# Will this change to a Trainium2 kernel pass its check?

The kernel runs 3 model parts in a row (gpt2xl, stablelm, starcoder3) on the 8 cores of one Trainium2 chip. It is written with Tile and Bass and kept as a source tree under src/, which a build step joins into one file. The check builds it, runs it in the instruction-level simulator with the race detector on, and compares the outputs with a reference. The source before the change passes.

## The change

~~~diff
--- a/src/chain.py
+++ b/src/chain.py
@@ -11,30 +11,36 @@
 FIRST, SECOND = CHUNKS
 def run(p):
     k, s, small, heads, att = p.k, p.scoped, p.small, p.heads, p.att
-    hT, vec = p.norm1.hT, p.small.first
-    own_h = p.shared.columns(FIRST, hT[0])
+    h, vec = p.norm1.columns, p.small.first
+    own_h = p.shared.columns(FIRST, p.norm1.hT)
     yield Lock(True)
-    swap = p.swap[0].exchange(side=False, more=p.shared.moves()).open()
-    p.prepare_first()
-    yield from s("qkv0", qkv.project_qk(k, FIRST, att, hT[0], heads, vec))
-    yield from s("qkv0", qkv.project_v(k, FIRST, att.v, hT[0], heads, small.value_bias))
+    p.shared.exchange.open()
+    p.shared.masks.build()
+    yield from s("qkv0", qkv.project_qk(k, FIRST, att, h, heads, vec))
+    maxima = attend.Maxima(k, heads)
+    for tile in FIRST.tiles:
+        yield from s("max0", maxima.scores(tile))
+    yield from s("qkv0", qkv.project_v(k, FIRST, att.v, h, heads, small.value_bias))
     yield from s("own0", p.shared.project(FIRST, own_h, att.shared, vec))
     yield from s("own1", p.shared.project(SECOND, p.norm1.own, att.shared, vec))
+    p.shared.exchange.send()
     yield Urgent(True)
-    yield from s("max0", attend.Maxima(k, heads).run(FIRST.tiles))
+    swap = p.swap[0].exchange().open()
+    p.pad_swaps()
+    for _ in FIRST.tiles:
+        yield from s("max0", maxima.turn())
     yield from s("mix0", attend.Mix(k, FIRST, heads, p.swap[0].sources()).run())
     p.wait_swap0 = swap.send()
     yield Lock(False)
     k.stream.issue(*p.wo.loads()[2:], after=p.wait_swap0)
+    yield Mark("swap0")
+    yield from s("own0", p.shared.attend(FIRST, p.swap[0].shared[HD:PARTS, :]))
     yield Urgent(False)
-    yield Mark("swap0")
-    yield from pause(EXCHANGE)
-    yield from s("own0", p.shared.attend(FIRST, p.swap[0].shared[HD:PARTS, :]))
+    yield from pause(0.4 * EXCHANGE)
     yield Urgent(True)
     yield from s("proj0", project(k, FIRST, p.wo, p.swap[0], p.own[0]))
     yield Mark("proj0")
-    p.small.flip()
-    p.small.rows3.rotation()
+    p.small.groups.flip()
     yield from urgent(s("ln2_0", p.norm2[0].run(p.own[0].x1, small.groups)))
     p.mlp = [mlp.Mlp(k, c, p.w, n, p.small.later) for c, n in zip(CHUNKS, p.norm2)]
     yield Mark("norm0")
--- a/src/common/exchange.py
+++ b/src/common/exchange.py
@@ -15,13 +15,13 @@
 def scatter(out, src, pattern, **sizes):
     return Move("rearrange", out, src, pattern, **sizes)
 class Exchange:
-    def __init__(self, k, moves, side=False, behind=()):
-        self.k, self.side, self.groups = k, side, [list(g) for g in (moves, behind) if g]
+    def __init__(self, k, moves, stream=None, behind=()):
+        self.k, self.stream, self.groups = k, stream, [list(g) for g in (moves, behind) if g]
     def add(self, behind):
         self.groups.append(list(behind))
     def open(self):
         outs = [m.out for g in self.groups for m in g]
-        self.block = self.k.tc.collective(replica_groups=GROUPS, shared_outs=outs, sems=len(self.groups), stream="side" if self.side else None)
+        self.block = self.k.tc.collective(replica_groups=GROUPS, shared_outs=outs, sems=len(self.groups), stream=self.stream)
         self.cc = self.block.__enter__()
         self.totals, self.left = [0] * len(self.groups), [(i, m) for i, g in enumerate(self.groups) for m in g]
         return self
@@ -40,6 +40,6 @@
     def send(self):
         self.push(len(self.left))
         return self.close()
-def exchange(k, moves, side=False):
-    return Exchange(k, moves, side).open().send()
+def exchange(k, moves, stream=None):
+    return Exchange(k, moves, stream).open().send()
 
--- a/src/common/sums.py
+++ b/src/common/sums.py
@@ -2,14 +2,14 @@
 from src.common.types import BF16, CORES, PARTS
 from src.common.weave import Lock, Until, pe
 class PartSum:
-    def __init__(self, k, name, groups, turns, width, side=False):
-        self.k, self.groups, self.turns, self.width, self.side = k, groups, turns, width, side
+    def __init__(self, k, name, groups, turns, width, stream=None):
+        self.k, self.groups, self.turns, self.width, self.stream = k, groups, turns, width, stream
         self.parts = k.arena.tile(name, [PARTS, CORES, width], BF16)
         self.exchange, self.follow, self.mark = None, [], None
     def turn_done(self, part, t):
         if t == self.turns - 2:
             yield Lock(True)
-            self.exchange = Exchange(self.k, self._moves(part), self.side, behind=self.follow).open()
+            self.exchange = Exchange(self.k, self._moves(part), self.stream, behind=self.follow).open()
             self.exchange.push(t + 1)
         elif t == self.turns - 1:
             self.exchange.push(1)
--- a/src/filler.py
+++ b/src/filler.py
@@ -9,26 +9,25 @@
 _, SECOND = CHUNKS
 def run(p):
     k, s, small, heads, att = p.k, p.scoped, p.small, p.heads, p.att
-    hT, vec = p.norm1.hT, p.small.first
+    h, vec = p.norm1.columns, p.small.first
     yield from pause(EXCHANGE)
-    p.norm1.order()
-    yield from s("qkv1", qkv.project_qk(k, SECOND, att, hT[1], heads, vec))
+    yield from s("qkv1", qkv.project_qk(k, SECOND, att, h, heads, vec))
     yield Until("swap0")
     p.prepare()
-    *down_loads, down_last = p.w.down_loads()
-    k.stream.issue(*p.w.up_loads(), down_last)
+    yield from s("order", p.norm1.order())
+    k.stream.issue(*p.w.up_loads(), *p.w.down_loads(), *p.small.later_loads())
     maxima, (t2, t3, t4, t5) = attend.Maxima(k, heads), SECOND.tiles
     yield from s("max1", maxima.run((t2, t3)))
     yield Until("proj0")
-    yield from s("qkv1", qkv.project_v(k, SECOND, att.v, hT[1], heads, small.value_bias))
+    yield from s("qkv1", qkv.project_v(k, SECOND, att.v, h, heads, small.value_bias))
     yield from s("max1", maxima.run((t4, t5)))
-    p.w.scale_bias()
     p.w2 = load2.Weights(k)
     yield Until("norm0")
-    k.stream.issue(*down_loads, after=p.norm2[0].wait)
+    p.small.flip_later()
+    p.w.scale_bias()
     yield from s("mix1", attend.Mix(k, SECOND, heads, p.swap[1].sources()).run())
     yield Lock(True)
-    wait = p.swap[1].exchange(side=True).open().send()
+    wait = p.swap[1].exchange("side").open().send()
     yield Lock(False)
     k.stream.issue(*p.w2.in_loads(), after=wait)
     yield Mark("swap1")
--- a/src/gpt2xl/attend.py
+++ b/src/gpt2xl/attend.py
@@ -3,7 +3,7 @@
 from src.gpt2xl.config import HD, OWN_HEADS, SCALE
 class Maxima:
     def __init__(self, k, heads):
-        self.k, self.heads, self.high = k, heads, {}
+        self.k, self.heads, self.high, self.waiting = k, heads, {}, []
     def scores(self, i):
         k, nc, c, heads = self.k, self.k.nc, self.k.consts, self.heads
         n, at = (i + 1) * PARTS, slice(i * PARTS, (i + 1) * PARTS)
@@ -17,12 +17,14 @@
                     nc.tensor.matmul(ps[:, b - a - PARTS : b - a], c.ident[:], c.mask_qk[:], start=False, stop=True)
                 nc.vector.tensor_reduce(high[:, h, piece : piece + 1], ps[:, : b - a], axis=ROW, op=ALU.max)
                 yield pe(b - a) + (b == n) * pe(PARTS), 0.6 * (b - a)
-        self.low = k.arena.tile("low", [PARTS, 32], BF16)
+        low = k.arena.tile("low", [PARTS, 32], BF16)
         pieces = (n - 1) // WIDE + 1
-        nc.vector.memset(self.low[:, OWN_HEADS:32], 0.0)
-        nc.vector.tensor_reduce(self.low[:, 0:OWN_HEADS], high[:, :, 0:pieces], axis=ROW, op=ALU.max, negate=True)
-    def turn(self, i, low):
+        nc.vector.memset(low[:, OWN_HEADS:32], 0.0)
+        nc.vector.tensor_reduce(low[:, 0:OWN_HEADS], high[:, :, 0:pieces], axis=ROW, op=ALU.max, negate=True)
+        self.waiting.append((i, low))
+    def turn(self):
         k, nc, heads = self.k, self.k.nc, self.heads
+        i, low = self.waiting.pop(0)
         ps = k.arena.flip()
         nc.tensor.transpose(ps[0:32, 0:PARTS], low[:], k.consts.ident[:])
         for h in range(OWN_HEADS):
@@ -33,14 +35,12 @@
                 nc.scalar.copy(out, ps[0:32, 0:PARTS])
         yield pe(PARTS), 0
     def run(self, tiles):
-        before = None
         for i in tiles:
             yield from self.scores(i)
-            if before:
-                yield from self.turn(*before)
-            before = (i, self.low)
+            if len(self.waiting) > 1:
+                yield from self.turn()
         yield 0, 1200
-        yield from self.turn(*before)
+        yield from self.turn()
 class Mix:
     def __init__(self, k, chunk, heads, send):
         self.k, self.chunk, self.heads, self.send = k, chunk, heads, send
--- a/src/gpt2xl/finish.py
+++ b/src/gpt2xl/finish.py
@@ -5,7 +5,7 @@
 class Finish:
     def __init__(self, k, chunk, own):
         self.k, self.chunk, self.own, self.every = k, chunk, own, {}
-        self.sum = PartSum(k, chunk.name("parts"), chunk.groups, chunk.turns, chunk.width, side=chunk.index == 1)
+        self.sum = PartSum(k, chunk.name("parts"), chunk.groups, chunk.turns, chunk.width, stream="side" if chunk.index else None)
         self.y = k.arena.tile(chunk.name("y0"), [PARTS, chunk.width], BF16)
     def add(self, piece=0):
         yield from self.sum.add(self.y, self.own.x1, COL, piece)
--- a/src/gpt2xl/ln1.py
+++ b/src/gpt2xl/ln1.py
@@ -13,7 +13,8 @@
         self.k, tile = k, k.arena.tile
         self.x = [tile("x", [PARTS, D], BF16) for _ in FIRST.tiles] + [tile("x_own1", [SECOND.n, D], BF16)]
         self.rows = []
-        self.hT = [tile(c.name("hT"), [PARTS, KT, c.tokens], BF16) for c in CHUNKS]
+        self.hT = tile("hT0", [PARTS, KT, FIRST.tokens], BF16)
+        self.hT1 = tile("hT1", [PARTS, KT, SECOND.tokens], BF16)
         self.own = tile("h1_own", [PARTS, KT, SECOND.n], BF16)
         self.every = tile("h1_every", [PARTS, CORES, KT, SECOND.n], BF16)
     def loads(self):
@@ -22,7 +23,7 @@
         own = x[ds(self.k.rank * SECOND.n + SECOND.start, SECOND.n), :]
         return out, Load([self.x[2]], [(self.x[2][:], own)])
     def prepare(self):
-        for t in (self.hT[0], self.own):
+        for t in (self.hT, self.own):
             self.k.nc.gpsimd.memset(t[LAST:PARTS, KT - 1, :], 0.0)
     def _stats(self, x, mv):
         v = self.k.nc.vector
@@ -73,7 +74,7 @@
                     nc.tensor.transpose(view[: rows_of(kt), i, j * PARTS : (j + 1) * PARTS], self.rows[j][:, kt * PARTS : kt * PARTS + rows_of(kt)], k.consts.ident[:])
             for i, kt in enumerate(kts):
                 r = slice(0, rows_of(kt))
-                gain, bias, out = vec.col("g_a", kt, r), vec.col("b_a", kt, r), self.hT[0][r, kt, :]
+                gain, bias, out = vec.col("g_a", kt, r), vec.col("b_a", kt, r), self.hT[r, kt, :]
                 if kt % 2:
                     nc.vector.tensor_scalar(out, view[r, i, :], gain, bias, op0=ALU.mult, op1=ALU.add)
                 else:
@@ -88,10 +89,15 @@
         temp = k.arena.tile("ln1_temp", [PARTS, full, n], F32)
         scale_shift(k, self.own[:, 0:full, :], view[:, 0:full, :], vec.cols("g_a", full), vec.cols("b_a", full), temp[:])
         nc.vector.tensor_scalar(self.own[low, full, :], view[low, full, :], vec.col("g_a", full, low), vec.col("b_a", full, low), op0=ALU.mult, op1=ALU.add)
-        self.wait = exchange(k, [gather(self.every[:].rearrange("p r k n -> p r (k n)"), self.own[:].rearrange("p k n -> p (k n)"), "R p f -> S p R f")], side=True)
+        self.wait = exchange(k, [gather(self.every[:].rearrange("p r k n -> p r (k n)"), self.own[:].rearrange("p k n -> p (k n)"), "R p f -> S p R f")], "side")
     def order(self):
-        out = self.hT[1][:].rearrange("p k (r n) -> p r k n", r=CORES)
-        half = CORES // 2
-        for r in (slice(0, half), slice(half, CORES)):
-            self.k.nc.vector.tensor_copy(out[:, r], self.every[:, r])
+        out, few = self.hT1[:].rearrange("p k (r n) -> p r k n", r=CORES), 2
+        for a in range(0, CORES, few):
+            self.k.nc.vector.tensor_copy(out[:, a : a + few], self.every[:, a : a + few])
+            yield 0, 1500
+    def columns(self, chunk, kt, tile=None):
+        if tile is None:
+            return self.every[:, :, kt, :] if chunk is SECOND else self.hT[:, kt, :]
+        at = tile * PARTS - chunk.start
+        return (self.hT1 if chunk is SECOND else self.hT)[:, kt, at : at + PARTS]
 
--- a/src/gpt2xl/plan.py
+++ b/src/gpt2xl/plan.py
@@ -17,7 +17,9 @@
         Item("ln1_temp", (KT - 1) * 64, F32, "ln1", "qkv0"),
         *[Item("ln1_" + n, w, F32, "ln1", "ln1", bufs=3) for n, w in (("bn", 24), ("mv", 3), ("newton", 4))],
         Item("ln1_sums", 2, F32, "ln1", "ln1"),
+        Item("hT0", KT * 256, BF16, "ln1", "qkv0"),
         Item("h1_every", KT * 512, BF16, "ln1", "qkv1"),
+        Item("hT1", KT * 512, BF16, "qkv0", "qkv1"),
         Item("h1_own", KT * 64, BF16, "ln1", "qkv1"),
         *[Item(n, KT * PARTS, BF16, "ln1", "qkv1") for n in ("w_q", "w_k", "w_qk")],
         *[Item(n, KT * OWN_COLS, BF16, "ln1", "qkv1") for n in ("w_v", "w_shared")],
@@ -56,7 +58,6 @@
     x1_from, h2_from = ("up0", "up0") if c.index else (proj, norm)
     rows = [
         ("avg", PARTS, F32, "ln1", norm), ("xg_own", c.width, BF16, "ln1", proj), ("x1", c.width, F32, x1_from, end),
-        ("hT", KT * c.tokens, BF16, "ln1", "qkv0" if c.index == 0 else "qkv1"),
         ("send_pair", CORES * n, BF16, att, proj), ("send_third", CORES * n, BF16, att, proj),
         ("mix_pair", CORES * n, BF16, att, proj), ("mix_third", (CORES + 1) * n, BF16, att, proj),
         ("mix_shared", n, BF16, "ln1", proj), ("mask_own", c.tokens, BF16, "ln1", "att1"), ("own_keys", c.tokens, F32, "ln1", "ln1"),
--- a/src/gpt2xl/qkv.py
+++ b/src/gpt2xl/qkv.py
@@ -17,19 +17,18 @@
     def max_rows(self, h, count):
         first = 0 if h == 1 else HD
         return slice(first, first + count)
-def project_qk(k, chunk, w, hT, heads, vec):
+def project_qk(k, chunk, w, h, heads, vec):
     nc, n = k.nc, chunk.tokens
     q, key = heads.q, heads.k
     for weights, bias, low, high in ((w.q, "b_q", q[0][LOW], q[1][HIGH]), (w.key, "b_k", key[0][LOW], key[1][HIGH]), (w.third, "b_qk", q[2][LOW], key[2][LOW])):
         ps = k.arena.acc()
-        yield from product(k, ps[:, :n], [(weights[:, kt, :], hT[:, kt, :]) for kt in range(KT)])
+        yield from product(k, ps[:, :n], [(weights[:, kt, :], h(chunk, kt)) for kt in range(KT)])
         cols = slice(chunk.start, chunk.end)
         nc.vector.tensor_scalar(low[:, cols], ps[LOW, :n], vec.col(bias, 0, LOW), None, op0=ALU.add)
         nc.scalar.activation(high[:, cols], ps[HIGH, :n], ACT.Identity, bias=vec.col(bias, 0, HIGH))
-def project_v(k, chunk, w, hT, heads, bias, tiles=None):
-    for t in tiles or chunk.tiles:
-        at = t * PARTS - chunk.start
+def project_v(k, chunk, w, h, heads, bias):
+    for t in chunk.tiles:
         ps = k.arena.acc()
-        yield from product(k, ps[:, :OWN_COLS], [(hT[:, kt, at : at + PARTS], w[:, kt, :]) for kt in range(KT)])
+        yield from product(k, ps[:, :OWN_COLS], [(h(chunk, kt, t), w[:, kt, :]) for kt in range(KT)])
         k.nc.vector.tensor_tensor(heads.v[:, t, :, 0:HD], ps[:, :OWN_COLS].rearrange("p (h e) -> p h e", e=HD), bias[:], ALU.add)
 
--- a/src/gpt2xl/shared.py
+++ b/src/gpt2xl/shared.py
@@ -1,4 +1,4 @@
-from src.common.exchange import gather
+from src.common.exchange import Exchange, gather
 from src.common.matmul import product
 from src.common.types import ACT, ALU, BF16, CORES, F32, NEG, PARTS, ROW, WIDE, ds
 from src.common.weave import pe
@@ -37,9 +37,10 @@
         self.k = k
         tile = k.arena.tile
         self.masks = Masks(k)
+        self.q = [tile(c.name("own_q"), [HD, c.n], BF16) for c in CHUNKS]
         self.own = [tile(c.name("own_kv"), [PARTS, c.n], BF16) for c in CHUNKS]
-        self.q = [tile(c.name("own_q"), [HD, c.n], BF16) for c in CHUNKS]
         self.kv = [tile(c.name("all_kv"), [PARTS, CORES, c.n], BF16) for c in CHUNKS]
+        self.exchange = Exchange(k, [gather(kv[:], own[:], "R p n -> S p R n") for kv, own in zip(self.kv, self.own)], "keys")
         self.v = tile("shared_v", [PARTS, 6, HD], BF16)
     def columns(self, c, hT):
         out = self.k.arena.tile(c.name("own_h"), [PARTS, KT, c.n], BF16)
@@ -56,8 +57,6 @@
         ps = k.arena.acc()
         yield from product(k, ps[LOW, 0:n], [(w[:, kt, PARTS : PARTS + HD], h[:, kt, :]) for kt in range(KT)], 7)
         nc.vector.tensor_scalar(self.q[c.index][:], ps[LOW, 0:n], vec.col("b_q_shared", 0, LOW), None, op0=ALU.add)
-    def moves(self):
-        return [gather(kv[:], own[:], "R p n -> S p R n") for kv, own in zip(self.kv, self.own)]
     def attend(self, c, out):
         k, nc, n, i = self.k, self.k.nc, c.n, c.index
         ident = k.consts.ident
--- a/src/gpt2xl/swap.py
+++ b/src/gpt2xl/swap.py
@@ -17,13 +17,12 @@
         self.k.nc.gpsimd.memset(self.shared[0:1, :], 1.0)
     def sources(self):
         return [self.send_pair[:], self.send_third[:]]
-    def exchange(self, side, more=()):
+    def exchange(self, stream=None):
         return Exchange(self.k, [
             scatter(self.pair[:], self.send_pair[:], PATTERN),
             scatter(self.third[0:HD, 1 : CORES + 1, :], self.send_third[:], PATTERN),
             scatter(self.third[HD:PARTS, 0:CORES, :], self.send_third[:], PATTERN),
-            *more,
-        ], side)
+        ], stream)
     def operands(self, w):
         out = [(self.pair[:, r, :], w.pair[r // 4][:, r % 4, :]) for r in range(CORES)]
         out += [(self.third[:, 2 * j + 1, :], w.third[:, j, :]) for j in range(CORES // 2)]
--- a/src/program.py
+++ b/src/program.py
@@ -30,7 +30,7 @@
         k.stream.issue(own)
         self.att = load.Attention(k)
         self.own = [load.OwnRows(k, c) for c in CHUNKS]
-        k.stream.issue(*self.att.loads(), *small.later_loads(), *(o.load() for o in self.own))
+        k.stream.issue(*self.att.loads(), small.groups.load(), *(o.load() for o in self.own))
         norm.prepare()
         self.heads = qkv.Heads(k)
         k.consts.masks()
@@ -40,11 +40,10 @@
             norm.flip_first(small.first)
             norm.flip_own(small.first)
         self.wo = load.Out(k)
-        k.stream.issue(*self.wo.loads()[:2], after=norm.wait)
+        k.stream.issue(*self.wo.loads()[:2])
         self.shared = SharedHead(k)
         self.swap = [Swap(k, c) for c in CHUNKS]
-    def prepare_first(self):
-        self.shared.masks.build()
+    def pad_swaps(self):
         self.wo.pad()
         for s in self.swap:
             s.prepare()
--- a/src/small.py
+++ b/src/small.py
@@ -48,8 +48,9 @@
         flat = self.value_bias[:].rearrange("p h e -> p (h e)")
         return [self.first.load(), Load([self.value_bias], [(flat, own.partition_broadcast(PARTS))])]
     def later_loads(self):
-        return [self.groups.load(), self.later.load(), self.groups3.load(), self.rows3.load()]
-    def flip(self):
-        for part in (self.groups, self.later, self.groups3):
+        return [self.later.load(), self.groups3.load(), self.rows3.load()]
+    def flip_later(self):
+        for part in (self.later, self.groups3):
             part.flip()
+        self.rows3.rotation()
 
--- a/src/starcoder3/out.py
+++ b/src/starcoder3/out.py
@@ -26,7 +26,7 @@
         for c in range(4):
             cols = slice(c * OUT_COL, (c + 1) * OUT_COL)
             moves.append(gather(self.out[:, :, cols], self.y[c * SLOT : c * SLOT + B], "R p c -> S p R c"))
-        self.exchange = Exchange(k, moves, side=True)
+        self.exchange = Exchange(k, moves, "side")
     def write(self, queue):
         queue.dma_start(self.k.outs[2][:, :].rearrange("s (r c) -> s r c", r=CORES), self.out[:])
 def project(k, every, w, small, x, y):
~~~

## Review

The change moves the key exchange to a stream named keys, moves hT tiles in the plan and reorders lock, urgent and swap steps. Which files make up src/ and where do they lie?

~~~text
$ wc -l src/*
     1 src/NAME
    18 src/beside.py
   206 src/build.py
    66 src/chain.py
    51 src/common/arena.py
    25 src/common/consts.py
    44 src/common/exchange.py
    29 src/common/groups.py
    24 src/common/kernel.py
    21 src/common/matmul.py
    24 src/common/norms.py
     4 src/common/order.py
    21 src/common/stream.py
    30 src/common/sums.py
    16 src/common/types.py
    64 src/common/vectors.py
    69 src/common/weave.py
    51 src/filler.py
   101 src/gpt2xl/attend.py
    37 src/gpt2xl/config.py
    30 src/gpt2xl/finish.py
    96 src/gpt2xl/ln1.py
    93 src/gpt2xl/load.py
    32 src/gpt2xl/mlp.py
    72 src/gpt2xl/plan.py
    75 src/gpt2xl/project.py
    34 src/gpt2xl/qkv.py
   105 src/gpt2xl/shared.py
    30 src/gpt2xl/swap.py
    14 src/main.py
     5 src/phases.py
    63 src/program.py
     7 src/schedule.py
    54 src/small.py
    21 src/stablelm/config.py
    28 src/stablelm/finish.py
    41 src/stablelm/load.py
    48 src/stablelm/mlp.py
    61 src/stablelm/norm.py
    28 src/stablelm/plan.py
    85 src/starcoder3/attend.py
    34 src/starcoder3/cache.py
    35 src/starcoder3/config.py
    53 src/starcoder3/load.py
    48 src/starcoder3/norm.py
    39 src/starcoder3/out.py
    40 src/starcoder3/plan.py
    56 src/starcoder3/qkv.py
    53 src/tail.py
  2282 total
~~~

The list shows the sources, with the gpt2xl plan in src/gpt2xl/plan.py and the arena in src/common/arena.py. Which phases bound each tile of the gpt2xl plan?

~~~text
$ cat -n src/gpt2xl/plan.py | sed -n '1,72p'
1	from src.common.arena import Item
2	from src.common.types import BF16, CORES, F32, PARTS, WIDE
3	from src.gpt2xl.config import CHUNKS, COL, D, HD, KT, MAIN_KT, OWN_COLS, OWN_HEADS, T, UP, UP_TILES
4	def shared():
5	    out = [
6	        Item("ident", PARTS, BF16, "ln1", "end"),
7	        Item("mask_qk", PARTS, BF16, "ln1", "att1"),
8	        Item("mask_kq", PARTS, BF16, "ln1", "att1"),
9	        Item("vec_first_rows", PARTS, BF16, "ln1", "ln1"),
10	        Item("vec_first", 30, F32, "ln1", "qkv1"),
11	        Item("same32", PARTS, F32, "ln1", "qkv1"),
12	        Item("same64", PARTS, F32, "ln1", "qkv1"),
13	        Item("b_v", OWN_COLS, BF16, "ln1", "qkv1"),
14	        Item("x", D, BF16, "ln1", "ln1", bufs=2),
15	        Item("x_own1", D, BF16, "ln1", "ln1"),
16	        Item("ln1_n", D, BF16, "ln1", "qkv0", bufs=4),
17	        Item("ln1_temp", (KT - 1) * 64, F32, "ln1", "qkv0"),
18	        *[Item("ln1_" + n, w, F32, "ln1", "ln1", bufs=3) for n, w in (("bn", 24), ("mv", 3), ("newton", 4))],
19	        Item("ln1_sums", 2, F32, "ln1", "ln1"),
20	        Item("h1_every", KT * 512, BF16, "ln1", "qkv1"),
21	        Item("h1_own", KT * 64, BF16, "ln1", "qkv1"),
22	        *[Item(n, KT * PARTS, BF16, "ln1", "qkv1") for n in ("w_q", "w_k", "w_qk")],
23	        *[Item(n, KT * OWN_COLS, BF16, "ln1", "qkv1") for n in ("w_v", "w_shared")],
24	        *[Item("own_" + n, w, F32, "ln1", "qkv1") for n, w in (("ranks", 8), ("rank", 1), ("row", 1), ("step", 2))],
25	        Item("shared_v", 6 * HD, BF16, "qkv0", "att1"),
26	        Item("own_stats", 8, F32, "qkv1", "att1"),
27	        Item("own_p", 768, BF16, "qkv1", "att1"),
28	        Item("own_pt", 6 * HD, BF16, "qkv1", "att1"),
29	        Item("wo_pair0", 4 * D, BF16, "ln1", "proj1"),
30	        Item("wo_pair1", 4 * D, BF16, "ln1", "proj1"),
31	        Item("wo_third", CORES // 2 * D, BF16, "ln1", "proj1"),
32	        Item("wo_shared", D, BF16, "ln1", "proj1"),
33	        Item("w_up_tail", UP, BF16, "qkv0", "up1b"),
34	        Item("w_down_last", D, BF16, "qkv0", "down1b"),
35	        Item("v_ones", T // PARTS * OWN_HEADS * (HD + 2), BF16, "ln1", "att1"),
36	        Item("high", 2 * OWN_HEADS, F32, "qkv1", "att1", bufs=3),
37	        Item("low", 32, BF16, "qkv1", "att1", bufs=3),
38	        Item("prob", WIDE, BF16, "qkv1", "att1", bufs=4),
39	        Item("rec", OWN_HEADS, F32, "qkv1", "att1", bufs=4),
40	        Item("mix_rows", OWN_HEADS * HD, BF16, "qkv1", "att1", bufs=4),
41	        Item("ln2_m", 2, F32, "proj0", "down0", bufs=2),
42	        Item("ln2_bn", 12, F32, "proj0", "down0", bufs=2),
43	        Item("ln2", 4, F32, "proj0", "down0", bufs=2),
44	        Item("ln2_newton", 4, F32, "proj0", "down0", bufs=2),
45	        Item("ln2_rows", 2 * COL, BF16, "proj0", "down0"),
46	        Item("ln2_temp", MAIN_KT * 32, F32, "proj0", "down0"),
47	        Item("ln2_tail_temp", PARTS, F32, "proj0", "down0"),
48	    ]
49	    out += [Item(f"w_up{b}", 4 * UP, BF16, "qkv0", "up1b") for b in range(3)]
50	    out += [Item(f"w_down{i}", 2 * D, BF16, "qkv0", "down1b") for i in range(3)]
51	    return out + [Item(f"{n}{h}", T, BF16, "ln1", "att1") for n in "qk" for h in range(OWN_HEADS)]
52	LIVES = (("qkv1", "proj0", "att1", "up0", "down0", "up1"), ("att1", "proj1", "down0", "up1", "down1b", "out3"))
53	def of_chunk(c, att, proj, norm, up, down, end):
54	    n = c.n
55	    last_up = "up1b" if c.index else up
56	    x1_from, h2_from = ("up0", "up0") if c.index else (proj, norm)
57	    rows = [
58	        ("avg", PARTS, F32, "ln1", norm), ("xg_own", c.width, BF16, "ln1", proj), ("x1", c.width, F32, x1_from, end),
59	        ("hT", KT * c.tokens, BF16, "ln1", "qkv0" if c.index == 0 else "qkv1"),
60	        ("send_pair", CORES * n, BF16, att, proj), ("send_third", CORES * n, BF16, att, proj),
61	        ("mix_pair", CORES * n, BF16, att, proj), ("mix_third", (CORES + 1) * n, BF16, att, proj),
62	        ("mix_shared", n, BF16, "ln1", proj), ("mask_own", c.tokens, BF16, "ln1", "att1"), ("own_keys", c.tokens, F32, "ln1", "ln1"),
63	        ("own_query", 1, F32, "ln1", "ln1"), ("own_kv", n, BF16, "qkv0", "att1"), ("own_q", n, BF16, "qkv0", "att1"),
64	        ("all_kv", CORES * n, BF16, "qkv0", "att1"), ("own_h", KT * n, BF16, "ln1", "qkv1"), ("h2_own", MAIN_KT * n, BF16, h2_from, up),
65	        ("h2_own_tail", 4 * n, BF16, h2_from, up), ("h2", CORES * MAIN_KT * n, BF16, h2_from, last_up),
66	        ("h2_tail", CORES * n, BF16, "ln1", last_up), ("hidden", len(UP_TILES) * c.tokens, BF16, up, down),
67	        ("part", c.turns * D, BF16, "up1b" if c.index else down, end), ("y0", c.width, BF16, "up1b" if c.index else down, end),
68	        ("parts", CORES * c.width, BF16, "up1b" if c.index else down, end),
69	    ]
70	    return [Item(c.name(name), *rest) for name, *rest in rows]
71	def items():
72	    return shared() + [item for c, lives in zip(CHUNKS, LIVES) for item in of_chunk(c, *lives)]
~~~

How does the arena place a tile, and how does it hand out PSUM banks for flip and acc?

~~~text
$ cat -n src/common/arena.py | sed -n '1,51p'
1	from src.common.types import BANK, BF16, F32, PARTS, size_of
2	from src.phases import INDEX
3	LIMIT = 207 * 1024
4	class Item:
5	    def __init__(self, name, elements, dtype, first, last, bufs=1):
6	        self.name, self.bufs = name, bufs
7	        self.each = (elements * size_of(dtype) + 31) // 32 * 32
8	        self.nbytes = self.each * bufs
9	        self.first, self.last = INDEX[first], INDEX[last]
10	def meet(a, b):
11	    return a.first <= b.last and b.first <= a.last
12	def first_fit(items):
13	    offsets, done, height = {}, [], 0
14	    for it in items:
15	        at = 0
16	        for other in sorted((o for o in done if meet(o, it)), key=lambda o: offsets[o.name]):
17	            if at + it.nbytes <= offsets[other.name]:
18	                break
19	            at = max(at, offsets[other.name] + other.nbytes)
20	        offsets[it.name] = at
21	        height = max(height, at + it.nbytes)
22	        done.append(it)
23	    return height, offsets
24	def place(items):
25	    tries = []
26	    for weight in (0, 1, 2, 4, 8, 16, 64):
27	        order = sorted(items, key=lambda i: (-(i.last - i.first + weight) * i.nbytes, i.name))
28	        tries.append(first_fit(order))
29	        order = sorted(items, key=lambda i: (-(i.last - i.first + 1) // (weight + 1), -i.nbytes, i.name))
30	        tries.append(first_fit(order))
31	    height, offsets = min(tries, key=lambda t: t[0])
32	    assert height <= LIMIT, f"the plan needs {height} bytes a partition"
33	    return offsets
34	class Arena:
35	    def __init__(self, tc, stack, items):
36	        self.items = {i.name: i for i in items}
37	        assert len(self.items) == len(items)
38	        self.offsets = place(items)
39	        self.pool = stack.enter_context(tc.sbuf_pool(name="arena", bufs=1))
40	        self.psum = stack.enter_context(tc.psum_pool(name="psum", bufs=2))
41	    def tile(self, name, shape, dtype):
42	        item, elements = self.items[name], 1
43	        for d in shape[1:]:
44	            elements *= d
45	        used = (elements * size_of(dtype) + 31) // 32 * 32
46	        assert used == item.each or (used < item.each and item.bufs == 1), (name, shape)
47	        return self.pool.tile(list(shape), dtype, name=name, tag=name, bufs=item.bufs, offset=self.offsets[name])
48	    def acc(self):
49	        return self.psum.tile([PARTS, BANK // 4], F32, name="acc", tag="acc", bufs=6)
50	    def flip(self, dtype=BF16):
51	        return self.psum.tile([PARTS, BANK // size_of(dtype)], dtype, name="flip" + str(size_of(dtype)), tag="flip", bufs=2)
~~~

The plan gives hT1 KT*512 elements from qkv0 to qkv1 once changed, and the tiles high and low (three buffers each) from qkv1 on, although the changed chain computes scores before project_v. The arena overlaps items of disjoint phases by offset. What is the whole order of the chain?

~~~text
$ cat -n src/chain.py | sed -n '1,66p'
1	from src import tail
2	from src.common.exchange import EXCHANGE, SUM
3	from src.common.weave import Lock, Mark, Until, Urgent, pause, urgent
4	from src.gpt2xl import attend, mlp, qkv
5	from src.gpt2xl.config import CHUNKS, HD
6	from src.gpt2xl.finish import Finish
7	from src.gpt2xl.project import project
8	from src.starcoder3 import load as load3
9	from src.starcoder3.cache import Cache
10	from src.common.types import PARTS
11	FIRST, SECOND = CHUNKS
12	def run(p):
13	    k, s, small, heads, att = p.k, p.scoped, p.small, p.heads, p.att
14	    hT, vec = p.norm1.hT, p.small.first
15	    own_h = p.shared.columns(FIRST, hT[0])
16	    yield Lock(True)
17	    swap = p.swap[0].exchange(side=False, more=p.shared.moves()).open()
18	    p.prepare_first()
19	    yield from s("qkv0", qkv.project_qk(k, FIRST, att, hT[0], heads, vec))
20	    yield from s("qkv0", qkv.project_v(k, FIRST, att.v, hT[0], heads, small.value_bias))
21	    yield from s("own0", p.shared.project(FIRST, own_h, att.shared, vec))
22	    yield from s("own1", p.shared.project(SECOND, p.norm1.own, att.shared, vec))
23	    yield Urgent(True)
24	    yield from s("max0", attend.Maxima(k, heads).run(FIRST.tiles))
25	    yield from s("mix0", attend.Mix(k, FIRST, heads, p.swap[0].sources()).run())
26	    p.wait_swap0 = swap.send()
27	    yield Lock(False)
28	    k.stream.issue(*p.wo.loads()[2:], after=p.wait_swap0)
29	    yield Urgent(False)
30	    yield Mark("swap0")
31	    yield from pause(EXCHANGE)
32	    yield from s("own0", p.shared.attend(FIRST, p.swap[0].shared[HD:PARTS, :]))
33	    yield Urgent(True)
34	    yield from s("proj0", project(k, FIRST, p.wo, p.swap[0], p.own[0]))
35	    yield Mark("proj0")
36	    p.small.flip()
37	    p.small.rows3.rotation()
38	    yield from urgent(s("ln2_0", p.norm2[0].run(p.own[0].x1, small.groups)))
39	    p.mlp = [mlp.Mlp(k, c, p.w, n, p.small.later) for c, n in zip(CHUNKS, p.norm2)]
40	    yield Mark("norm0")
41	    yield from pause(EXCHANGE)
42	    yield Until("swap1")
43	    p.mlp[0].prepare()
44	    yield from s("up0", p.mlp[0].up())
45	    yield Until("proj1")
46	    finish = p.finish = Finish(k, FIRST, p.own[0])
47	    finish.sum.follow, finish.sum.mark = p.norm2[1].moves(), "rows1"
48	    yield from s("down0", p.mlp[0].down(finish.sum.turn_done))
49	    yield Mark("sum0")
50	    yield from pause(SUM)
51	    yield Urgent(True)
52	    yield from s("norm2", finish.add())
53	    yield from s("norm2", p.stable.run(finish.y, small, finish.store()))
54	    yield Urgent(False)
55	    p.w3, p.cache = load3.Weights(k), Cache(k)
56	    k.stream.issue(*p.w2.down_loads(), after=p.stable.wait)
57	    for pair in range(3):
58	        p.cache.load_keys(pair)
59	    k.stream.issue(*p.w3.in_loads())
60	    p.w2.pad()
61	    yield from s("gate2", p.mlp2.gate_up())
62	    yield Mark("gate2")
63	    yield from s("down2", p.mlp2.down(p.finish2.sum.turn_done))
64	    finish.write(k.nc.sync)
65	    p.finish2.residual(finish.rows_of_all())
66	    yield from tail.run(p)
~~~

The plan uses names such as ln1, qkv0 and att1 for lifetimes. What does src/phases.py hold as its list of phases?

~~~text
$ grep -rnE 'PHASES|INDEX|ln1 |"ln1"|phases|schedule|def scoped|EXCHANGE|GROUPS' src
src/main.py:8:from src.schedule import run
src/starcoder3/norm.py:1:from src.common.exchange import EXCHANGE, Exchange, gather
src/starcoder3/norm.py:31:        yield 0, 2000 + EXCHANGE
src/starcoder3/plan.py:6:        Item("avg3", PARTS, F32, "ln1", "down1b"),
src/starcoder3/plan.py:7:        Item("bias_rows", 2 * QC + 2 * KC, BF16, "ln1", "out3"),
src/starcoder3/plan.py:8:        Item("ones_row", SLOT, BF16, "ln1", "out3"),
src/starcoder3/plan.py:9:        Item("cos_sin", 2, BF16, "ln1", "qkv3"),
src/starcoder3/plan.py:10:        Item("turn_m", PARTS, BF16, "ln1", "qkv3"),
src/starcoder3/plan.py:11:        Item("turn_s", PARTS, BF16, "ln1", "qkv3"),
src/starcoder3/plan.py:27:        Item("q_pad", PAIRS * SLOT, BF16, "ln1", "att3"),
src/starcoder3/plan.py:37:        Item("x3", OUT_COL, BF16, "ln1", "out3"),
src/chain.py:2:from src.common.exchange import EXCHANGE, SUM
src/chain.py:31:    yield from pause(EXCHANGE)
src/chain.py:41:    yield from pause(EXCHANGE)
src/beside.py:1:from src.common.exchange import EXCHANGE
src/beside.py:10:    yield from pause(1.5 * EXCHANGE)
src/filler.py:1:from src.common.exchange import EXCHANGE
src/filler.py:13:    yield from pause(EXCHANGE)
src/filler.py:35:    yield from pause(1.6 * EXCHANGE)
src/filler.py:43:    yield from pause(1.5 * EXCHANGE)
src/tail.py:1:from src.common.exchange import EXCHANGE, SUM
src/tail.py:21:    yield from pause(0.9 * EXCHANGE)
src/common/arena.py:2:from src.phases import INDEX
src/common/arena.py:9:        self.first, self.last = INDEX[first], INDEX[last]
src/common/exchange.py:2:GROUPS = [list(range(CORES))]
src/common/exchange.py:3:EXCHANGE = 10000
src/common/exchange.py:24:        self.block = self.k.tc.collective(replica_groups=GROUPS, shared_outs=outs, sems=len(self.groups), stream="side" if self.side else None)
src/common/kernel.py:13:        self.stack.enter_context(self.tc.manual_schedule())
src/small.py:11:        Item("vec_groups_rows", g.COL, BF16, "ln1", "att1"), Item("vec_groups", 64, F32, "ln1", "up1"),
src/small.py:12:        Item("vec_later_rows", PARTS, BF16, "ln1", "att1"), Item("vec_later", 33, F32, "ln1", "down1b"),
src/small.py:13:        Item("vec_groups3_rows", c.COL, BF16, "ln1", "att1"), Item("vec_groups3", 32, F32, "ln1", "down1b"),
src/phases.py:2:    "ln1", "qkv0", "qkv1", "proj0", "att1", "up0", "proj1", "down0", "up1", "gate2", "down2", "up1b", "down1a", "down1b",
src/phases.py:5:INDEX = {name: i for i, name in enumerate(ORDER)}
src/program.py:3:from src.gpt2xl.ln1 import Norm1
src/program.py:16:    def scoped(self, name, stage):
src/program.py:37:        with k.nc.named_scope("ln1"):
src/gpt2xl/plan.py:6:        Item("ident", PARTS, BF16, "ln1", "end"),
src/gpt2xl/plan.py:7:        Item("mask_qk", PARTS, BF16, "ln1", "att1"),
src/gpt2xl/plan.py:8:        Item("mask_kq", PARTS, BF16, "ln1", "att1"),
src/gpt2xl/plan.py:9:        Item("vec_first_rows", PARTS, BF16, "ln1", "ln1"),
(73 lines in all)
~~~

ORDER puts qkv0 and qkv1 second and third, and hT0 ends at qkv0, one phase before high begins. The change runs scores after project_qk and before project_v, while high and low begin at qkv1 and hT0 lasts to qkv0; hT1 begins at qkv0 yet is created in ln1. The hazard is shared bytes. Which docs page says what overlapping tiles do?

~~~text
$ grep -rnE 'pool\.tile\([^)]*offset|offset=N|at a fixed offset|overlapping (tile|byte)|same bytes' docs
(library or docs, not printed)
~~~

docs/trainium-docs/programming-models/02-tile.md points at lines 48 to 62, under Tile offsets. When does a tile that shares bytes wait for an older one?

~~~text
$ cat -n docs/trainium-docs/programming-models/02-tile.md | sed -n '44,72p'
(library or docs, not printed)
~~~

02-tile.md line 48 says that, for tiles placed with offset=, a first write waits for the last use of tiles written earlier on its bytes, so high over hT0 would wait for project_v behind it on the PE. Placement decides whether high lies over hT0. Which sizes do the chunks give?

~~~text
$ cat -n src/gpt2xl/config.py | sed -n '1,37p'
1	from src.common.types import ALL, CORES, PARTS
2	T, D, FF = 768, 1600, 6400
3	HEADS, HD = 25, 64
4	EPS = 1e-05
5	SCALE = 0.125
6	KT = 13
7	LAST = D - (KT - 1) * PARTS
8	OWN_HEADS = 3
9	OWN_COLS = OWN_HEADS * HD
10	SHARED = CORES * OWN_COLS
11	UP = FF // CORES
12	UP_TILES = [PARTS] * (UP // PARTS) + [UP % PARTS]
13	COL = 400
14	BLOCKS = 3
15	TAIL = COL - BLOCKS * PARTS
16	MAIN_KT = 4 * BLOCKS
17	SHARDS = {
18	    "gpt2xl_w_up": (None, ALL),
19	    "gpt2xl_b_up": (ALL,),
20	    "gpt2xl_w_down": (ALL, None),
21	}
22	class Chunk:
23	    def __init__(self, index, start, end, ranges):
24	        self.index, self.start, self.end, self.ranges = index, start, end, ranges
25	        self.tokens = end - start
26	        self.n = self.tokens // CORES
27	        self.tiles = range(start // PARTS, end // PARTS)
28	        self.groups = PARTS // self.n
29	        self.width = D // self.groups
30	        self.pieces = self.width // COL
31	        self.turns = self.n * CORES // PARTS
32	    def name(self, text):
33	        return f"{text}{self.index}"
34	CHUNKS = (
35	    Chunk(0, 0, 256, ((0, 0, 24), (24, 192, 8))),
36	    Chunk(1, 256, 768, ((0, 256, 64),)),
37	)
~~~

Which items does src/stablelm hold, and in which phases do they live?

~~~text
$ grep -rnE 'Item\(|^[A-Z].* = |items|for .* in |^        \(|\], *$' src/stablelm/plan.py
4:def items():
6:        Item("avg2_a", PARTS, F32, "ln1", "up1"),
7:        Item("avg2_b", PARTS, F32, "ln1", "up1"),
8:        Item("x2", COL, BF16, "ln1", "down1b"),
9:        Item("n2_rows", PREV_COL, BF16, "up1", "up1"),
10:        Item("n2_temp", 12 * OWN, F32, "up1", "up1"),
11:        Item("h2s_own", MAIN_KT * OWN, BF16, "up1", "gate2"),
12:        Item("h2s_tail", 4 * OWN, BF16, "up1", "gate2"),
13:        Item("h2s_dup16", OWN, BF16, "up1", "gate2"),
14:        Item("h2s_dup48", OWN, BF16, "up1", "gate2"),
15:        Item("h2s", CORES * MAIN_KT * OWN, BF16, "up1", "gate2"),
16:        Item("h2s_mixed", CORES * OWN, BF16, "up1", "gate2"),
17:        Item("w_in2_dup", 3 * 2 * HID, BF16, "up0", "gate2"),
18:        Item("w_in2_mixed", 2 * HID, BF16, "up0", "gate2"),
19:        Item("tanh2", T, F32, "gate2", "gate2", bufs=2),
20:        Item("silu2", T, F32, "gate2", "gate2", bufs=2),
21:        Item("hidden2", (TILES + 1) * TURNS * PARTS, BF16, "up1", "down2"),
22:        Item("part2", TURNS * D, BF16, "down2", "down1b"),
23:        Item("parts2", CORES * COL, BF16, "down2", "down1b"),
24:        Item("y1", COL, BF16, "down2", "qkv3"),
26:    out += [Item(f"w_in2_{b}", 4 * 2 * HID, BF16, "att1", "gate2") for b in range(3)]
27:    out += [Item(f"w_down2_{i}", 3 * D, BF16, "up0", "down2") for i in range(2)]
28:    return out + [Item("n2_" + n, s, F32, "up1", "up1") for n, s in (("bn", 12), ("a", 2), ("b", 2), ("stats", 4), ("stats_newton", 4))]
~~~

The phases grep lists vec_groups, vec_later and vec_groups3 with their row tiles up to att1, and the change splits flip in two. Which loads, flips and other tiles does src/small.py hold?

~~~text
$ cat -n src/small.py | sed -n '1,54p'
1	from src.common.arena import Item
2	from src.common.stream import Load
3	from src.common.types import BF16, F32, PARTS, ds
4	from src.common.vectors import GroupVectors, Vectors
5	from src.gpt2xl import config as g
6	from src.stablelm import config as s
7	from src.starcoder3 import config as c
8	from src.starcoder3.load import Small
9	def items():
10	    return [
11	        Item("vec_groups_rows", g.COL, BF16, "ln1", "att1"), Item("vec_groups", 64, F32, "ln1", "up1"),
12	        Item("vec_later_rows", PARTS, BF16, "ln1", "att1"), Item("vec_later", 33, F32, "ln1", "down1b"),
13	        Item("vec_groups3_rows", c.COL, BF16, "ln1", "att1"), Item("vec_groups3", 32, F32, "ln1", "down1b"),
14	    ]
15	class SmallInputs:
16	    def __init__(self, k):
17	        self.k, ins, rank = k, k.ins, k.rank
18	        first = self.first = Vectors(k, "vec_first")
19	        for key in ("g_a", "b_a"):
20	            first.add_all(key, ins["gpt2xl_" + key], g.D)
21	        for key in ("b_q", "b_k"):
22	            first.add(key, ins["gpt2xl_" + key][ds(rank * g.OWN_COLS, PARTS)])
23	        b_q, b_k, b_v = (ins["gpt2xl_" + key] for key in ("b_q", "b_k", "b_v"))
24	        third = ds(rank * g.OWN_COLS + PARTS, g.HD)
25	        first.add("b_qk", b_q[third], b_k[third])
26	        first.add("b_kv", b_k[g.SHARED : g.D], b_v[g.SHARED : g.D])
27	        first.add("b_q_shared", b_q[g.SHARED : g.D])
28	        self.value_bias = k.arena.tile("b_v", [PARTS, g.OWN_HEADS, g.HD], BF16)
29	        groups = self.groups = GroupVectors(k, "vec_groups", g.COL)
30	        later = self.later = Vectors(k, "vec_later")
31	        later.add_all("b_up", ins["gpt2xl_b_up"], g.UP)
32	        for key in ("g_m", "b_m"):
33	            groups.add("gpt2xl_" + key, ins["gpt2xl_" + key][:])
34	            vector = ins["stablelm_" + key]
35	            groups.add("stablelm_" + key, vector[0 : s.PREV])
36	            at = s.PREV + 3 * PARTS
37	            later.add_all(key + "_dup", vector[s.PREV : at], 3 * PARTS)
38	            later.add(key + "_dup16", vector[at : at + s.TAIL])
39	            later.add(key + "_dup48", vector[at + s.TAIL : s.D])
40	        groups3 = self.groups3 = GroupVectors(k, "vec_groups3", c.COL)
41	        for key in ("g_a", "b_a"):
42	            vector = ins["starcoder3_" + key]
43	            groups3.add(key, vector[0 : c.PREV])
44	            later.add_all(key + "_dup", vector[c.PREV : c.D], c.D - c.PREV)
45	        self.rows3 = Small(k)
46	    def first_loads(self):
47	        own = self.k.ins["gpt2xl_b_v"][ds(self.k.rank * g.OWN_COLS, g.OWN_COLS)]
48	        flat = self.value_bias[:].rearrange("p h e -> p (h e)")
49	        return [self.first.load(), Load([self.value_bias], [(flat, own.partition_broadcast(PARTS))])]
50	    def later_loads(self):
51	        return [self.groups.load(), self.later.load(), self.groups3.load(), self.rows3.load()]
52	    def flip(self):
53	        for part in (self.groups, self.later, self.groups3):
54	            part.flip()
~~~

small.py shows groups, later and groups3 as separate tiles, so split flips share no rows. Which sizes does src/stablelm/config.py give?

~~~text
$ cat -n src/stablelm/config.py | sed -n '1,21p'
1	from src.common.types import ALL, CORES, PARTS
2	T, D, FF = 192, 2048, 5632
3	PREV = 1600
4	REPEAT = D - PREV
5	EPS = 1e-06
6	OWN = T // CORES
7	SLOT = 32
8	HID = FF // CORES
9	TILES = HID // PARTS
10	HALF = HID - TILES * PARTS
11	TURNS = 2
12	TURN = OWN // TURNS
13	COL = D // 4
14	BLOCKS, PREV_COL, TAIL = 3, 400, 16
15	MAIN_KT = 15
16	SPLIT = REPEAT - PREV_COL
17	SHARDS = {
18	    "stablelm_w_gate": (None, ALL),
19	    "stablelm_w_up": (None, ALL),
20	    "stablelm_w_down": (ALL, None),
21	}
~~~

config.py gives HID 704 and D 2048. A first fit by size puts hT0 at 77824 to 84480, after three wo tiles of 12800, and high and low likely inside it, since prob and mix_rows fill the ln1_n hole. Which engine first writes high in scores, and from which PSUM tiles?

~~~text
$ cat -n src/gpt2xl/attend.py | sed -n '1,48p'
1	from src.common.types import ACT, ALU, BF16, CORES, F32, PARTS, ROW, WIDE
2	from src.common.weave import pe
3	from src.gpt2xl.config import HD, OWN_HEADS, SCALE
4	class Maxima:
5	    def __init__(self, k, heads):
6	        self.k, self.heads, self.high = k, heads, {}
7	    def scores(self, i):
8	        k, nc, c, heads = self.k, self.k.nc, self.k.consts, self.heads
9	        n, at = (i + 1) * PARTS, slice(i * PARTS, (i + 1) * PARTS)
10	        high = self.high[i] = k.arena.tile("high", [PARTS, OWN_HEADS, 2], F32)
11	        for h in range(OWN_HEADS):
12	            for piece, a in enumerate(range(0, n, WIDE)):
13	                b = min(a + WIDE, n)
14	                ps = k.arena.acc()
15	                nc.tensor.matmul(ps[:, : b - a], heads.q[h][:, at], heads.k[h][:, a:b], start=True, stop=b < n)
16	                if b == n:
17	                    nc.tensor.matmul(ps[:, b - a - PARTS : b - a], c.ident[:], c.mask_qk[:], start=False, stop=True)
18	                nc.vector.tensor_reduce(high[:, h, piece : piece + 1], ps[:, : b - a], axis=ROW, op=ALU.max)
19	                yield pe(b - a) + (b == n) * pe(PARTS), 0.6 * (b - a)
20	        self.low = k.arena.tile("low", [PARTS, 32], BF16)
21	        pieces = (n - 1) // WIDE + 1
22	        nc.vector.memset(self.low[:, OWN_HEADS:32], 0.0)
23	        nc.vector.tensor_reduce(self.low[:, 0:OWN_HEADS], high[:, :, 0:pieces], axis=ROW, op=ALU.max, negate=True)
24	    def turn(self, i, low):
25	        k, nc, heads = self.k, self.k.nc, self.heads
26	        ps = k.arena.flip()
27	        nc.tensor.transpose(ps[0:32, 0:PARTS], low[:], k.consts.ident[:])
28	        for h in range(OWN_HEADS):
29	            out = heads.q[h][heads.max_rows(h, 32), i * PARTS : (i + 1) * PARTS]
30	            if h == 1:
31	                nc.vector.tensor_copy(out, ps[0:32, 0:PARTS])
32	            else:
33	                nc.scalar.copy(out, ps[0:32, 0:PARTS])
34	        yield pe(PARTS), 0
35	    def run(self, tiles):
36	        before = None
37	        for i in tiles:
38	            yield from self.scores(i)
39	            if before:
40	                yield from self.turn(*before)
41	            before = (i, self.low)
42	        yield 0, 1200
43	        yield from self.turn(*before)
44	class Mix:
45	    def __init__(self, k, chunk, heads, send):
46	        self.k, self.chunk, self.heads, self.send = k, chunk, heads, send
47	        self.last = chunk.tiles[-1]
48	    def scores(self, h, j):
~~~

attend.py line 18 shows that the vector engine first writes high, reading an acc tile, so a wait there also holds that PSUM bank. The layout was worked by hand and stays likely. Does the check end in a cycle?

## Verdict

1. The change runs scores for FIRST between project_qk and project_v. Before, project_v came first, so hT0's last read preceded high and low.
2. Plan: hT0 ends at qkv0 while high and low still begin at qkv1, so first_fit may overlap them. 02-tile.md line 48, on tiles placed with offset=: a tile's first write waits for the last use of tiles written earlier on its bytes.
3. Placement, by hand: the order by size likely wins. Prob and mix_rows likely fill the ln1_n hole; own_p, own_pt, low and high likely fall within hT0.
4. The vector engine's tensor_reduce into high (attend.py line 18) then waits for project_v on the tensor engine. acc has six buffers (arena.py line 49): project_qk takes three, scores six, and project_v's first is the tenth, reusing the fourth, which that blocked tensor_reduce must read. That is a cycle.
5. hT1 from qkv0: first writes decide waits, and order() writes late; this layout leaves hT1 where it was.
6. Split flips: flip_later precedes scale_bias and Mark swap1; groups flips before ln2_0. The split is closed for these users.
7. The overlap under hT0 weighs most.

Forecast: deadlock.

## The check

~~~text
tile_stack_gpt2xl_stablelm_starcoder3.py: 47 modules, 2133 lines
E   concourse.bass_interp.DeadlockException: Deadlock detected!
E   Tile high_520 (needed by I-524, InstTensorReduce from src/gpt2xl/attend.py:18) is waiting for a slot of tag 'high' (without tag= or offset=, a tile's tag is its name) of pool 'arena' (bufs=3); live tiles on the bytes of that tag's free slots: hT0_110.
E   Tile acc_560 (needed by I-561, InstMatmult from src/common/matmul.py:5) is waiting for a slot of tag 'acc' (without tag= or offset=, a tile's tag is its name) of pool 'psum' (bufs=6); all of that tag's slots are held by acc_521, acc_526, acc_531, acc_541, acc_546, acc_551.
E   If the tiles on a line above must be live at the same time, raise bufs= for their tag or give some of them another tag.
E   If tiles on the same bytes must be live at the same time, give one of them other bytes, for example with offset= or a larger ring window.
Core 0 deadlocked waiting for tile slot high_520 (space=SB, bytes=4096, tag=Some("high_arena_95")) in I-524
Core 0 deadlocked waiting for tile slot acc_560 (space=PSUM, bytes=262144, tag=Some("acc_psum_98")) in I-561
(cores stuck: [0]; every core's waits and its program are in check.log)
1 failed
~~~

## Finding the cause

The printed output answers yes: high_520 at attend.py:18 waits on bytes where hT0_110 is live, and acc_560 at matmul.py:5 waits on six held acc slots. This patch is to find out whether starting high and low at qkv0 removes the cycle.

The message names tile high_520, needed by the tensor_reduce at src/gpt2xl/attend.py:18, waiting on bytes where hT0_110 is live, and acc_560, needed by the matmul at src/common/matmul.py:5, waiting while six acc tiles are held. The change in src/chain.py moved maxima.scores for FIRST ahead of project_v, which still reads hT0 through columns. The plan kept high and low starting at qkv1, after hT0's last phase qkv0, so first_fit in arena.py was free to overlap them. The first tensor_reduce waits for hT0's last reader in project_v; project_v's matmul likely is the one that needs acc_560, whose slot that tensor_reduce has to free. The plan's first phase for high and low no longer matches their first use.

~~~diff
--- a/src/gpt2xl/plan.py
+++ b/src/gpt2xl/plan.py
@@ -35,8 +35,8 @@
         Item("w_up_tail", UP, BF16, "qkv0", "up1b"),
         Item("w_down_last", D, BF16, "qkv0", "down1b"),
         Item("v_ones", T // PARTS * OWN_HEADS * (HD + 2), BF16, "ln1", "att1"),
-        Item("high", 2 * OWN_HEADS, F32, "qkv1", "att1", bufs=3),
-        Item("low", 32, BF16, "qkv1", "att1", bufs=3),
+        Item("high", 2 * OWN_HEADS, F32, "qkv0", "att1", bufs=3),
+        Item("low", 32, BF16, "qkv0", "att1", bufs=3),
         Item("prob", WIDE, BF16, "qkv1", "att1", bufs=4),
         Item("rec", OWN_HEADS, F32, "qkv1", "att1", bufs=4),
         Item("mix_rows", OWN_HEADS * HD, BF16, "qkv1", "att1", bufs=4),
~~~

The build likely gets past the slot deadlock, since first_fit then keeps high and low off hT0 and every other tile that lives in qkv0. The two items are small, so the plan likely stays under its limit, and the check likely passes, with scores still ahead of project_v.

~~~text
tile_stack_gpt2xl_stablelm_starcoder3.py: 47 modules, 2133 lines
Relative error of output 0 in the simulator: 3.961e-03
Relative error of output 1 in the simulator: 5.584e-03
Relative error of output 2 in the simulator: 6.183e-03
1 passed
~~~

## Why

In src/chain.py the change put FIRST's maxima.scores ahead of its project_v, which reads hT0. src/gpt2xl/plan.py ended hT0 at qkv0 and started high at qkv1, so first_fit could give them the same bytes. For tiles placed with offset=, 02-tile.md has a tile's first write wait for the last use of tiles written earlier on its bytes. The build stopped with high_520, needed by the tensor_reduce at src/gpt2xl/attend.py:18, waiting on hT0_110's bytes, and acc_560, likely project_v's, on six held slots, one of which that tensor_reduce likely frees. Starting high and low at qkv0 passed with the order kept; low's part is not isolated. With FIRST's scores ahead of its project_v, the check failed with high and low from qkv1 and passed with both from qkv0; the source before passed with qkv1 and those scores after project_v.

Read before the verdict: src/gpt2xl/plan.py:1-72, src/common/arena.py:1-51, src/chain.py:1-66, docs/trainium-docs/programming-models/02-tile.md:44-72, src/gpt2xl/config.py:1-37, src/small.py:1-54, src/stablelm/config.py:1-21, src/gpt2xl/attend.py:1-48.
